# Will this change to a Trainium2 kernel pass its check?

The kernel runs 4 model parts in a row (moonenc, mixerb, ret350, qwenmoe) on the 8 cores of one Trainium2 chip. It is written with Tile and Bass and kept as a source tree under src/, which a build step joins into one file. The check builds it, runs it in the instruction-level simulator with the race detector on, and compares the outputs with a reference. The source before the change passes.

## The change

~~~diff
--- /dev/null
+++ b/src/moonenc/first.py
@@ -0,0 +1,78 @@
+from concourse import bass
+from src.common.mm import accumulate
+from src.common.norms import STATS, inv_sqrt
+from src.common.order import preload, warm
+from src.common.types import ACT, ALU, BF16, F32
+from src.moonenc.config import EPS, GOT, HEAD, KP, KT, TILES, TURNED, WIDTH
+from src.moonenc.qkv import rotate
+FLIP_BANKS, OUT_BANKS, WARM_BANK = (1, 2), (3, 4, 5), 6
+PARTS = (("k", 1), ("q", 0), ("v", 2))
+def load(ctx):
+    act, sp, ins = ctx.nc.scalar, ctx.nc.sync, ctx.ins
+    x, src = ctx.keep("f.x", [128, TILES, WIDTH], BF16), ins["moonenc_x"].rearrange("(k p) c -> p k c", p=128)
+    for j in range(TILES):
+        act.dma_start(out=x[:, j, :], in_=src[:, j, :])
+    w, core = ctx.keep("f.raw", [KP, KT, 3, HEAD], BF16), ctx.core(sp)
+    for name, z in PARTS:
+        sp.dma_start(out=w[:, :, z, :], in_=ins[f"moonenc_w_{name}"][0].rearrange("(k p) n -> p k n", p=KP)[:, :, bass.ds(core * HEAD, HEAD)])
+    gain = ctx.keep("f.gain", [KP, KT], BF16)
+    act.dma_start(out=gain[:], in_=ins["moonenc_g_a"][0].rearrange("(k p) -> p k", p=KP))
+    raw = ctx.keep("f.angles", [128, 2, TILES, TURNED // 2], BF16)
+    for j, key in enumerate(("moonenc_cos", "moonenc_sin")):
+        act.dma_start(out=raw[:, j], in_=ins[key].rearrange("(k p) n -> p k n", p=128))
+def tables(ctx):
+    pool, raw = ctx.nc.gpsimd, ctx.held("f.angles")
+    turn = ctx.keep("f.turn", [128, TILES, 2, TURNED // 2, 2], BF16)
+    for k in range(2):
+        pool.tensor_copy(turn[:, :, 0, :, k], raw[:, 0])
+        pool.tensor_scalar(turn[:, :, 1, :, k], raw[:, 1], -1.0 if k == 0 else 1.0, None, ALU.mult)
+def weights(ctx):
+    gain, raw = ctx.tile("f.gain32", [KP, KT], F32), ctx.held("f.raw")
+    ctx.nc.scalar.activation(gain[:], ctx.held("f.gain")[:], ACT.Copy)
+    w = ctx.keep("f.w", [KP, KT, 3, HEAD], BF16)
+    for k in range(KT):
+        ctx.nc.scalar.activation(w[:, k], raw[:, k], ACT.Copy, scale=gain[:, k : k + 1])
+class Tile:
+    def __init__(self, ctx, j):
+        self.ctx, self.nc, self.j, self.x = ctx, ctx.nc, j, ctx.held("f.x")[:, j, :]
+    def stats(self):
+        v, st = self.nc.vector, self.ctx.tile(f"f.stats{self.j}", [128, STATS + 3], F32)
+        v.bn_stats(st[:, :STATS], self.x)
+        v.bn_aggr(st[:, STATS : STATS + 2], st[:, :STATS])
+        self.mean, self.rstd = st[:, STATS : STATS + 1], st[:, STATS + 2 : STATS + 3]
+        inv_sqrt(self.ctx, self.rstd, st[:, STATS + 1 : STATS + 2], EPS)
+    def center(self):
+        v = self.nc.vector
+        self.h, self.diag = self.ctx.tile(f"f.h{self.j % 2}", [128, WIDTH], BF16), self.ctx.tile(f"f.diag{self.j % 2}", [128, 128], BF16)
+        v.tensor_scalar(self.h[:], self.x, self.mean, None, ALU.subtract)
+        v.tensor_scalar(self.diag[:], self.ctx.held("ident")[:], self.rstd, None, ALU.mult)
+    def flip(self):
+        ps = self.ctx.mem.bank("f.flip", FLIP_BANKS[self.j % 2], [KP, KT, 128], F32)
+        for k in range(KT):
+            accumulate(self.nc, ps[:, k, :], [(self.h[:, KP * k : KP * (k + 1)], self.diag[:])])
+        self.hT = self.ctx.tile(f"f.hT{self.j % 2}", [KP, KT, 128], BF16)
+        self.nc.scalar.activation(self.hT[:], ps[:], ACT.Copy)
+    def products(self):
+        w, got = self.ctx.held("f.w"), self.ctx.held("m.got")
+        ps = self.ctx.mem.bank("f.out", OUT_BANKS[self.j % 3], [128, GOT - 1], F32)
+        accumulate(self.nc, ps[:], [(self.hT[:, k, :], w[:, k].rearrange("p z d -> p (z d)")) for k in range(KT)])
+        out = got[:, self.j, : GOT - 1]
+        self.nc.scalar.activation(out, ps[:], ACT.Copy)
+        both = out[:, : 2 * HEAD].rearrange("p (z d) -> p z d", z=2)
+        rotate(self.ctx, both[:, :, :TURNED], self.ctx.held("f.turn")[:, self.j], f"f.t{self.j % 2}")
+def run(ctx):
+    tiles = [Tile(ctx, j) for j in range(TILES)]
+    preload(ctx, ACT.Exp)
+    weights(ctx)
+    tiles[0].stats()
+    tables(ctx)
+    for j in range(TILES + 1):
+        if j + 1 < TILES:
+            tiles[j + 1].stats()
+        if j < TILES:
+            tiles[j].center()
+            tiles[j].flip()
+        if j:
+            tiles[j - 1].products()
+        warm(ctx, WARM_BANK, 0.4)
+
--- a/src/moonenc/plan.py
+++ b/src/moonenc/plan.py
@@ -1,6 +1,7 @@
 from src.common.stream import rows
 from src.common.types import BF16
 from src.moonenc.config import GOT, HEADS, HEAD, HIDDEN, HT, KP, KT, LAYERS, OWN, TILES, TURNED, WIDTH
+GAINS = ((0, "m"), (1, "a"), (1, "m"))
 STAGES = ["start"] + [f"moonenc.{i}.{s}" for i in range(LAYERS) for s in ("qkv", "attend", "project", "mlp")] + ["moonenc.end"]
 def buffers():
     first, last = "start", "moonenc.end"
@@ -16,8 +17,8 @@
         "m.hT.up": KT * OWN * 2,
         "m.send": HEADS * 3 * HEAD * 2,
         "m.got": TILES * GOT * 2,
-        "m.t1": HEADS * TURNED * 2,
-        "m.t2": HEADS * TURNED * 2,
+        "m.t.1": HEADS * TURNED * 2,
+        "m.t.2": HEADS * TURNED * 2,
         "m.qT": TILES * 256,
         "m.kT": TILES * 256,
         "m.mixN": TILES * HEAD * 2,
@@ -26,13 +27,26 @@
     }
     for k in range(2):
         sizes |= {f"m.negmax{k}": 64, f"m.diag{k}": 256, f"m.prob{k}": TILES * 256, f"m.rec{k}": 64}
-    sizes |= {f"m.gain.{norm}{i}": WIDTH * 2 for norm in "am" for i in range(LAYERS)}
-    return {name: (size, first, last) for name, size in sizes.items()}
+    sizes |= {f"m.gain.{norm}{i}": WIDTH * 2 for i, norm in GAINS}
+    out = {name: (size, first, last) for name, size in sizes.items()}
+    at_start = {
+        "f.x": TILES * WIDTH * 2,
+        "f.raw": KT * 3 * HEAD * 2,
+        "f.w": KT * 3 * HEAD * 2,
+        "f.gain": 64,
+        "f.gain32": 64,
+        "f.angles": TILES * TURNED * 2,
+        "f.turn": TILES * 2 * TURNED * 2,
+    }
+    at_start |= {f"f.stats{j}": 64 for j in range(TILES)}
+    for k in range(2):
+        at_start |= {f"f.h{k}": WIDTH * 2, f"f.diag{k}": 256, f"f.hT{k}": KT * 256, f"f.t{k}.1": 2 * TURNED * 2, f"f.t{k}.2": 2 * TURNED * 2}
+    return out | {name: (size, first, first) for name, size in at_start.items()}
 def loads(i):
     out, stage = [], f"moonenc.{i}."
     def pick(ap):
         return ap[i]
-    for w in ("k", "q", "v"):
+    for w in ("k", "q", "v") if i else ():
         out += rows(stage + w, f"moonenc_w_{w}", KP, KT, WIDTH, stage + "qkv", BF16, pick)
     out += rows(stage + "o", "moonenc_w_o", KP, KT, WIDTH, stage + "project", BF16, pick)
     out += rows(stage + "up", "moonenc_w_up", KP, KT, HIDDEN, stage + "mlp", BF16, pick, lambda ins: ins["moonenc_b_up"][i : i + 1, :])
--- a/src/moonenc/qkv.py
+++ b/src/moonenc/qkv.py
@@ -18,11 +18,11 @@
         accumulate(nc, out[:], [(hT[:, k, :], w[f"moonenc.{i}.{name}"][:, k, :]) for k in range(KT)])
         made = nc.scalar.activation(send[:, :, z, :], out[:].rearrange("p (h e) -> p h e", e=HEAD), ACT.Copy)
         if z < 2:
-            rotate(ctx, send[:, :, z, :TURNED])
+            rotate(ctx, send[:, :, z, :TURNED], ctx.held("m.turn")[:], "m.t")
     ctx.net.scatter("got", send[:].rearrange("p h z e -> p h (z e)"), "R (k i) S d -> S (i R) k d", made, k=TILES)
-def rotate(ctx, x):
-    v, turn, shape = ctx.nc.vector, ctx.held("m.turn"), [OWN, HEADS, TURNED]
-    t1, t2 = ctx.tile("m.t1", shape, BF16), ctx.tile("m.t2", shape, BF16)
+def rotate(ctx, x, turn, tag):
+    v, shape = ctx.nc.vector, list(x.shape)
+    t1, t2 = ctx.tile(f"{tag}.1", shape, BF16), ctx.tile(f"{tag}.2", shape, BF16)
     cos, sin = (turn[:, j].rearrange("p n two -> p (n two)")[:, None, :].to_broadcast(shape) for j in range(2))
     pairs = lambda ap: ap.rearrange("p h (n two) -> p h n two", two=2)
     v.tensor_tensor(t1[:], x, cos, ALU.mult)
--- a/src/moonenc/start.py
+++ b/src/moonenc/start.py
@@ -1,44 +1,40 @@
-from src.common.order import warm
 from src.common.rows import own
-from src.common.types import ACT, ALU, BF16, F32
+from src.common.types import ACT, BF16, F32
 from src.moonenc.config import GOT, HEAD, KP, KT, LAYERS, OWN, TILES, TURNED, WIDTH
-X_BANK, WARM_BANK = 0, 7
-def load(ctx):
-    act, ins = ctx.nc.scalar, ctx.ins
+from src.moonenc.plan import GAINS
+X_BANK = 0
+def load_later(ctx):
+    core, ins = ctx.core(ctx.nc.sync), ctx.ins
     x = ctx.keep("m.x", [OWN, WIDTH], BF16)
-    act.dma_start(out=x[:], in_=own(ins["moonenc_x"], ctx.core(act)))
-    tile, src = gain(ctx, 0, "a")
-    act.dma_start(out=tile[:], in_=src)
+    out = [(x, x[:], own(ins["moonenc_x"], core))]
     raw = ctx.keep("m.turn.raw", [OWN, 2, TURNED // 2], BF16)
     for j, key in enumerate(("moonenc_cos", "moonenc_sin")):
-        act.dma_start(out=raw[:, j, :], in_=own(ins[key], ctx.core(act)))
+        out.append((raw, raw[:, j, :], own(ins[key], core)))
+    for i, norm in GAINS:
+        tile = ctx.keep(f"m.gain.{norm}{i}", [OWN, WIDTH], BF16)
+        out.append((tile, tile[:], ins[f"moonenc_g_{norm}"][i : i + 1, :].partition_broadcast(OWN)[:, 0, :]))
+    line = ctx.keep("m.line", [1, LAYERS, WIDTH], BF16)
+    return out + [(line, line[:], ins["moonenc_b_down"][None])]
+def open_round(ctx, i):
+    got = {"got": ctx.held("m.got")[:, :, : GOT - 1]} if i else {}
+    ctx.net.open(**got, mix=ctx.held("m.mix")[:].rearrange("p (r d) -> p r d", d=HEAD))
+def prepare(ctx):
+    nc = ctx.nc
+    for name in ("m.qT", "m.kT"):
+        nc.gpsimd.memset(ctx.keep(name, [128, TILES * 128], BF16)[:], 0.0)
+    nc.gpsimd.memset(ctx.keep("m.got", [128, TILES, GOT], BF16)[:, :, GOT - 1 :], 1.0)
     ctx.kept["m.hT.up"] = hT = ctx.tile("m.hT.up", [KP + 1, KT, OWN], BF16)
-    act.dma_start(out=hT[KP : KP + 1, 0, :], in_=ctx.held("ones")[:1, :OWN])
-def gain(ctx, i, norm):
-    return ctx.keep(f"m.gain.{norm}{i}", [OWN, WIDTH], BF16), ctx.ins[f"moonenc_g_{norm}"][i : i + 1, :].partition_broadcast(OWN)[:, 0, :]
-def load_later(ctx):
-    out = []
-    for i, norm in ((0, "m"), (1, "a"), (1, "m")):
-        tile, src = gain(ctx, i, norm)
-        out.append((tile, tile[:], src))
-    line = ctx.keep("m.line", [1, LAYERS, WIDTH], BF16)
-    return out + [(line, line[:], ctx.ins["moonenc_b_down"][None])]
-def open_round(ctx):
-    ctx.net.open(got=ctx.held("m.got")[:, :, : GOT - 1], mix=ctx.held("m.mix")[:].rearrange("p (r d) -> p r d", d=HEAD))
-def run(ctx):
-    nc, raw, x = ctx.nc, ctx.held("m.turn.raw"), ctx.held("m.x")
-    got = ctx.keep("m.got", [128, TILES, GOT], BF16)
-    nc.vector.memset(got[:, :, GOT - 1 :], 1.0)
-    for name in ("m.qT", "m.kT"):
-        nc.vector.memset(ctx.keep(name, [128, TILES * 128], BF16)[:], 0.0)
+    nc.scalar.dma_start(out=hT[KP : KP + 1, 0, :], in_=ctx.held("ones")[:1, :OWN])
     ctx.keep("m.mix", [OWN, WIDTH], BF16)
-    open_round(ctx)
+    open_round(ctx, 0)
+def residual(ctx):
     ident = ctx.held("ident")
     res = ctx.kept["m.res"] = ctx.mem.bank("m.res", X_BANK, [OWN, WIDTH], F32)
-    nc.tensor.matmul(res[:], ident[:OWN, :OWN], x[:], start=True, stop=False, skip_group_check=True)
-    warm(ctx, WARM_BANK, 1.0)
-    turn = ctx.keep("m.turn", [OWN, 2, TURNED // 2, 2], BF16)
+    ctx.nc.tensor.matmul(res[:], ident[:OWN, :OWN], ctx.held("m.x")[:], start=True, stop=False, skip_group_check=True)
+def turn(ctx):
+    nc, raw = ctx.nc, ctx.held("m.turn.raw")
+    both = ctx.keep("m.turn", [OWN, 2, TURNED // 2, 2], BF16)
     for k in range(2):
-        nc.scalar.activation(turn[:, 0, :, k], raw[:, 0, :], ACT.Copy)
-        nc.scalar.activation(turn[:, 1, :, k], raw[:, 1, :], ACT.Copy, scale=-1.0 if k == 0 else 1.0)
+        nc.scalar.activation(both[:, 0, :, k], raw[:, 0, :], ACT.Copy)
+        nc.scalar.activation(both[:, 1, :, k], raw[:, 1, :], ACT.Copy, scale=-1.0 if k == 0 else 1.0)
 
--- a/src/qwenmoe/attend.py
+++ b/src/qwenmoe/attend.py
@@ -72,5 +72,5 @@
         if k > 1 and k % HEADS == 1:
             j = ORDER[(k - 2) // HEADS]
             ctx.net.gather(f"mix{j}", mixT[:, j].rearrange("p a n -> p (a n)"), "R p c -> S p R c")
-    warm(ctx, WARM_BANK, 3.4)
+    warm(ctx, WARM_BANK, 2.8)
 
--- a/src/ret350/retain.py
+++ b/src/ret350/retain.py
@@ -28,7 +28,7 @@
     project(ctx, 0, part, first)
     project(ctx, 1, part, gated(ctx, 1, mix))
     ctx.net.scatter("parts", part[:].rearrange("p r m n -> p r (m n)"), "R p S c -> S p R c")
-    warm(ctx, WARM_BANK, 4.0)
+    warm(ctx, WARM_BANK, 2.6)
 def blend(ctx, t):
     sf, v = ctx.held("r.sf"), ctx.held("r.v")
     mix = ctx.mem.bank("r.mixps", MIX_BANKS[t], [128, HEAD_V], F32)
--- a/src/schedule.py
+++ b/src/schedule.py
@@ -5,44 +5,47 @@
 from src.common.stream import smalls, weave
 from src.common.types import ACT
 from src.mixerb import channels, end as mixerb_end, plan as mixerb_plan, prepare as mixerb_prepare, tokens
-from src.moonenc import attend as moonenc_attend, plan as moonenc_plan, qkv as moonenc_qkv, start as moonenc_start, tail as moonenc_tail
+from src.moonenc import attend as moonenc_attend, first as moonenc_first, plan as moonenc_plan, qkv as moonenc_qkv, start as moonenc_start, tail as moonenc_tail
 from src.qwenmoe import attend as qwenmoe_attend, plan as qwenmoe_plan, prepare as qwenmoe_prepare, project, qkv as qwenmoe_qkv
 from src.ret350 import end as ret350_end, fold, plan as ret350_plan, qkvg, retain, tables, tail
 STAGES = moonenc_plan.STAGES + mixerb_plan.STAGES + ret350_plan.STAGES + qwenmoe_plan.STAGES
-WINDOWS = (1.7, 2.4, 4.0, 2.8, 4.9, 1.0, 6.4, 5.6, 5.2, 99)
+WINDOWS = (3.6, 4.0, 2.8, 4.9, 1.0, 6.4, 5.6, 5.2, 99)
 def start(c):
     consts.make(c)
+    moonenc_first.load(c)
+    moonenc_start.prepare(c)
+    c.stream.window("start", WINDOWS[0])
+    warm(c, 7, 3.2)
+    moonenc_first.run(c)
     mixerb_prepare.clear(c)
     qwenmoe_prepare.clear(c)
-    c.core(c.nc.sync)
-    moonenc_start.load(c)
-    c.stream.window("start", WINDOWS[0])
-    warm(c, 7, 2.6)
-    moonenc_start.run(c)
 def moonenc(c):
     for i in range(2):
-        moonenc_qkv.run(c, i)
-        c.stream.window(f"moonenc.{i}.attend", WINDOWS[1 + 2 * i])
         if i:
+            moonenc_qkv.run(c, i)
+            c.stream.window("moonenc.1.attend", WINDOWS[2])
             vectors.turn(c)
             tables.rotation(c)
             tables.gaps(c)
-        warm(c, 7, 2.2)
+            warm(c, 7, 2.2)
         moonenc_attend.run(c, i)
-        c.stream.window(f"moonenc.{i}.project", WINDOWS[2 + 2 * i])
+        c.stream.window(f"moonenc.{i}.project", WINDOWS[1 + 2 * i])
         if i:
             tables.decay(c)
+        else:
+            moonenc_start.residual(c)
+            moonenc_start.turn(c)
         preload(c, ACT.Gelu_apprx_tanh)
         warm(c, 7, 1.9)
         moonenc_tail.project(c, i)
-        tokens.open_round(c) if i else moonenc_start.open_round(c)
+        tokens.open_round(c) if i else moonenc_start.open_round(c, 1)
         moonenc_tail.mlp(c, i)
 def mixerb(c):
     tokens.norm(c)
-    c.stream.window("mixerb.tokens", WINDOWS[5])
+    c.stream.window("mixerb.tokens", WINDOWS[4])
     qwenmoe_prepare.tables(c)
     tokens.run(c)
-    c.stream.window("mixerb.up", WINDOWS[6])
+    c.stream.window("mixerb.up", WINDOWS[5])
     mixerb_end.open_round(c)
     channels.residual(c)
     channels.hidden(c)
@@ -52,21 +55,21 @@
     qwenmoe_qkv.clear(c)
     mixerb_end.run(c)
 def ret350(c):
-    c.stream.window("ret350.qkvg", WINDOWS[7])
+    c.stream.window("ret350.qkvg", WINDOWS[6])
     fold.run(c, "kq")
     mixerb_end.natural(c)
     qkvg.run(c)
     retain.open_round(c)
     retain.run(c)
     store(c, 1)
-    c.stream.window("ret350.project", WINDOWS[8])
+    c.stream.window("ret350.project", WINDOWS[7])
     tail.residual(c)
     tail.project(c)
     ret350_end.open_round(c)
     tail.hidden(c)
     ret350_end.run(c)
 def qwenmoe(c):
-    c.stream.window("qwenmoe.qkv", WINDOWS[9])
+    c.stream.window("qwenmoe.qkv", WINDOWS[8])
     ret350_end.natural(c)
     for name in "kqv":
         qwenmoe_prepare.fold(c, name, (4, 5, 6, 7))
@@ -83,8 +86,8 @@
     buffers = consts.buffers(STAGES[0], STAGES[-1]) | vectors.buffers(STAGES[0], STAGES[-1])
     buffers |= moonenc_plan.buffers() | mixerb_plan.buffers() | ret350_plan.buffers() | qwenmoe_plan.buffers()
     first, second = moonenc_plan.loads(0), moonenc_plan.loads(1)
-    early = smalls(4, moonenc_start.load_later) + smalls(5, vectors.load) + smalls(4, tables.load)
-    loads = first[:2] + weave(first[2:], early) + weave(second, smalls(8, mixerb_prepare.load) + smalls(6, qwenmoe_prepare.load))
+    early = smalls(7, moonenc_start.load_later) + smalls(5, vectors.load) + smalls(4, tables.load)
+    loads = weave(first, early) + weave(second, smalls(8, mixerb_prepare.load) + smalls(6, qwenmoe_prepare.load))
     loads += mixerb_plan.loads() + ret350_plan.loads() + qwenmoe_plan.loads()
     ctx = Ctx(tc, ins, outs, STAGES, buffers, loads)
     with ctx.stack, tc.manual_schedule():
~~~

## Review

Nothing has been printed yet beyond the change itself, which adds src/moonenc/first.py and moves the first projection there. Which files make up src/, so that the memory code can be found?

~~~text
$ wc -l src/*
    1 src/NAME
  206 src/build.py
   48 src/common/arena.py
   18 src/common/consts.py
   30 src/common/ctx.py
   39 src/common/exchange.py
   21 src/common/flip.py
    7 src/common/fold.py
   23 src/common/mlp.py
    4 src/common/mm.py
   59 src/common/norms.py
   12 src/common/order.py
   12 src/common/results.py
    7 src/common/rows.py
   11 src/common/softmax.py
  101 src/common/stream.py
    3 src/common/types.py
   22 src/common/vectors.py
   20 src/main.py
   39 src/mixerb/channels.py
    8 src/mixerb/config.py
   26 src/mixerb/end.py
   41 src/mixerb/plan.py
   20 src/mixerb/prepare.py
   43 src/mixerb/tokens.py
   68 src/moonenc/attend.py
   10 src/moonenc/config.py
   39 src/moonenc/plan.py
   30 src/moonenc/qkv.py
   43 src/moonenc/start.py
   37 src/moonenc/tail.py
   75 src/qwenmoe/attend.py
    9 src/qwenmoe/config.py
   38 src/qwenmoe/plan.py
   56 src/qwenmoe/prepare.py
   16 src/qwenmoe/project.py
   41 src/qwenmoe/qkv.py
   11 src/ret350/config.py
   26 src/ret350/end.py
   15 src/ret350/fold.py
   55 src/ret350/plan.py
   72 src/ret350/qkvg.py
   54 src/ret350/retain.py
   43 src/ret350/tables.py
   30 src/ret350/tail.py
   92 src/schedule.py
 1681 total
~~~

The list shows 44 source files besides NAME and build.py, with memory likely in src/common/arena.py, 48 lines, and the change adding one more. How does src/common/arena.py place a buffer of a given name and size, what does it reuse, and how does it hand out PSUM banks?

~~~text
$ cat -n src/common/arena.py | sed -n '1,48p'
1	from concourse import bass
2	SBUF_BYTES = 192 * 1024 - 512
3	BANK_BYTES = 2048
4	BANKS = 8
5	ALIGN = 64
6	def round_up(n, to=ALIGN):
7	    return -(-n // to) * to
8	def pack(buffers, place):
9	    placed, top = [], 0
10	    for name, (size, first, last) in sorted(buffers.items(), key=lambda b: (-b[1][0], b[0])):
11	        size, lo, hi = round_up(size), place[first], place[last]
12	        assert lo <= hi, name
13	        at = 0
14	        for start, end, _ in sorted((s, e, n) for s, e, a, b, n in placed if a <= hi and lo <= b):
15	            if at + size <= start:
16	                break
17	            at = max(at, end)
18	        placed.append((at, at + size, lo, hi, name))
19	        top = max(top, at + size)
20	    return {n: s for s, _, _, _, n in placed}, top
21	class Arena:
22	    def __init__(self, tc, stack, stages, buffers):
23	        self.nc = tc.nc
24	        self.place = {name: k for k, name in enumerate(stages)}
25	        self.buffers = buffers
26	        self.offsets, self.work_bytes = pack(buffers, self.place)
27	        self.ring_bytes = (SBUF_BYTES - self.work_bytes) // ALIGN * ALIGN
28	        self.sbuf = stack.enter_context(tc.tile_pool(name="arena", bufs=1))
29	        self.psum = stack.enter_context(tc.tile_pool(name="banks", bufs=1, space=bass.MemoryType.PSUM))
30	        self.count = 0
31	    def _name(self, name):
32	        self.count += 1
33	        return f"{name.replace('.', '_')}_{self.count}"
34	    def tile(self, name, shape, dtype):
35	        size = bytes_of(shape, dtype)
36	        assert size <= round_up(self.buffers[name][0]), (name, size)
37	        return self.sbuf.tile(shape, dtype, name=self._name(name), offset=self.offsets[name])
38	    def ring_tile(self, name, shape, dtype, at):
39	        assert at + bytes_of(shape, dtype) <= self.ring_bytes, name
40	        return self.sbuf.tile(shape, dtype, name=self._name(name), offset=self.work_bytes + at)
41	    def bank(self, name, bank, shape, dtype):
42	        assert bank * BANK_BYTES + bytes_of(shape, dtype) <= BANKS * BANK_BYTES, name
43	        return self.psum.tile(shape, dtype, name=self._name(name), offset=bank * BANK_BYTES)
44	def bytes_of(shape, dtype):
45	    n = 4 if "32" in str(dtype) else 2
46	    for s in shape[1:]:
47	        n *= s
48	    return n
~~~

The change removes m.gain.a0, renames m.t1 and m.t2, and adds buffers that live in the stage start. What sizes and stage spans does src/moonenc/plan.py hold today, against which the added ones must fit?

~~~text
$ cat -n src/moonenc/plan.py | sed -n '1,39p'
1	from src.common.stream import rows
2	from src.common.types import BF16
3	from src.moonenc.config import GOT, HEADS, HEAD, HIDDEN, HT, KP, KT, LAYERS, OWN, TILES, TURNED, WIDTH
4	STAGES = ["start"] + [f"moonenc.{i}.{s}" for i in range(LAYERS) for s in ("qkv", "attend", "project", "mlp")] + ["moonenc.end"]
5	def buffers():
6	    first, last = "start", "moonenc.end"
7	    sizes = {
8	        "m.x": WIDTH * 2,
9	        "m.line": LAYERS * WIDTH * 2,
10	        "m.turn": 2 * TURNED * 2,
11	        "m.turn.raw": TURNED * 2,
12	        "m.stats": 64,
13	        "m.diag": 256,
14	        "m.h": WIDTH * 2,
15	        "m.hT": KT * OWN * 2,
16	        "m.hT.up": KT * OWN * 2,
17	        "m.send": HEADS * 3 * HEAD * 2,
18	        "m.got": TILES * GOT * 2,
19	        "m.t1": HEADS * TURNED * 2,
20	        "m.t2": HEADS * TURNED * 2,
21	        "m.qT": TILES * 256,
22	        "m.kT": TILES * 256,
23	        "m.mixN": TILES * HEAD * 2,
24	        "m.mix": WIDTH * 2,
25	        "m.hid": HT * OWN * 2,
26	    }
27	    for k in range(2):
28	        sizes |= {f"m.negmax{k}": 64, f"m.diag{k}": 256, f"m.prob{k}": TILES * 256, f"m.rec{k}": 64}
29	    sizes |= {f"m.gain.{norm}{i}": WIDTH * 2 for norm in "am" for i in range(LAYERS)}
30	    return {name: (size, first, last) for name, size in sizes.items()}
31	def loads(i):
32	    out, stage = [], f"moonenc.{i}."
33	    def pick(ap):
34	        return ap[i]
35	    for w in ("k", "q", "v"):
36	        out += rows(stage + w, f"moonenc_w_{w}", KP, KT, WIDTH, stage + "qkv", BF16, pick)
37	    out += rows(stage + "o", "moonenc_w_o", KP, KT, WIDTH, stage + "project", BF16, pick)
38	    out += rows(stage + "up", "moonenc_w_up", KP, KT, HIDDEN, stage + "mlp", BF16, pick, lambda ins: ins["moonenc_b_up"][i : i + 1, :])
39	    return out + rows(stage + "down", "moonenc_w_down", 128, HT, WIDTH, stage + "mlp", BF16, pick)
~~~

The added code uses WIDTH, HEAD, KP, KT, TILES, TURNED, GOT and EPS. What values does src/moonenc/config.py give them?

~~~text
$ cat -n src/moonenc/config.py | sed -n '1,10p'
1	NAME = "moonenc"
2	LAYERS = 2
3	ROWS, OWN, TILES = 640, 80, 5
4	WIDTH, HEADS, HEAD = 416, 8, 52
5	KP, KT = 104, 4
6	HIDDEN, HT = 1664, 13
7	TURNED = 32
8	SCALE = 0.138675049
9	EPS = 1e-5
10	GOT = 3 * HEAD + 1
~~~

Config gives WIDTH 416, HEAD 52, TILES 5, TURNED 32. Open hazards: token order, buffers of later stages overlapping the f. tiles, round 0 without got. Which rows does own select, and where are collectives opened?

~~~text
$ grep -rnE 'def own|rearrange\("\(|net\.(open|scatter|gather|to_first)|return ap|bass\.ds' src
src/qwenmoe/project.py:13:        ctx.net.to_first(f"out{j}", lambda rank: [(every[:, rank, :], own[:])])
src/qwenmoe/prepare.py:12:            out.append((raw, raw[:, j, :, a, :], ctx.ins[key].rearrange("(k p) n -> p k n", p=128)))
src/qwenmoe/attend.py:12:    ctx.net.open(residual=residual[:], y2=all_rows(ctx, 2), **mixes, **results)
src/qwenmoe/attend.py:74:            ctx.net.gather(f"mix{j}", mixT[:, j].rearrange("p a n -> p (a n)"), "R p c -> S p R c")
src/mixerb/end.py:11:    ctx.net.open(y0=all_rows(ctx, 0), **halves, y1=all_rows(ctx, 1))
src/mixerb/end.py:17:        return unit, lambda: ctx.net.gather(f"x{h}", unit[:].rearrange("p k n -> p (k n)"), "R p c -> S p R c")
src/mixerb/tokens.py:10:    ctx.net.open(got=ctx.keep("x.got", [128, TILES, SLICE], BF16)[:], mix=ctx.keep("x.mix", [OWN, 8, SLICE], BF16)[:])
src/mixerb/tokens.py:22:    ctx.net.scatter("got", h[:], "R (k i) (S c) -> S (i R) k c", made, k=TILES)
src/mixerb/tokens.py:39:    ctx.net.scatter("mix", back[:], "R (i S) k c -> S (k i) R c", made, S=8)
src/ret350/retain.py:10:    ctx.net.open(parts=ctx.keep("r.parts", [128, 8, KT, 32], BF16)[:].rearrange("p r m n -> p r (m n)"))
src/ret350/retain.py:30:    ctx.net.scatter("parts", part[:].rearrange("p r m n -> p r (m n)"), "R p S c -> S p R c")
src/ret350/end.py:9:    ctx.net.open(x=ctx.keep("q.x", [128, 8, KT, NEXT], BF16)[:].rearrange("p r k n -> p r (k n)"))
src/ret350/end.py:13:    send = lambda: ctx.net.gather("x", unit[:].rearrange("p k n -> p (k n)"), "R p c -> S p R c")
src/ret350/end.py:24:    ctx.net.scatter("residual", own[OWN - NEXT :].rearrange("p a c -> p (a c)"), "R (k i) (S c) -> S (i R) k c", k=NEXT_TILES)
src/ret350/tables.py:12:        out.append((raw, raw[:, j], ctx.ins[key].rearrange("(k p) n -> p k n", p=128)))
src/ret350/tables.py:18:    out.append((lead, lead[:], ahead[bass.ds(half(ctx, nc.sync), 1)].rearrange("a p k -> (a p) k")))
src/ret350/tables.py:28:        nc.vector.tensor_copy(own[:, j], table[:, j, :, bass.ds(half(ctx, nc.vector) * 32, 32)])
src/ret350/qkvg.py:39:    nc.vector.tensor_copy(own[:, fs[0] : fs[-1] + 1], by_tile[:, :, :, bass.ds(half(ctx, nc.vector) * 32, 32)])
src/common/stream.py:42:            src = pick(ins[key]).rearrange("(k p) n -> p k n", p=kp)
src/common/results.py:8:    every = ctx.held(f"y{index}.rows")[:, :].rearrange("(j r) c -> r j c", r=CORES)
src/common/results.py:9:    ctx.net.to_first(f"y{index}", lambda rank: [(every[rank], own)])
src/common/rows.py:4:def own(ap, core):
src/common/rows.py:5:    return ap.rearrange("(j r) c -> r j c", r=CORES)[bass.ds(core, 1)].rearrange("a j c -> (a j) c")
src/common/rows.py:6:def own_line(ap, core):
src/common/rows.py:7:    return ap.rearrange("(j r) -> r j", r=CORES)[bass.ds(core, 1)]
src/common/vectors.py:10:        src = ctx.ins[key].rearrange("(a z n) -> z a n", a=2, z=2) if n == 2 else ctx.ins[key].rearrange("(k p) -> k p", p=128)
src/moonenc/start.py:27:    ctx.net.open(got=ctx.held("m.got")[:, :, : GOT - 1], mix=ctx.held("m.mix")[:].rearrange("p (r d) -> p r d", d=HEAD))
src/moonenc/plan.py:34:        return ap[i]
src/moonenc/attend.py:68:    ctx.net.scatter("mix", head.out[:], "R (i S) k d -> S (k i) R d", head.made, S=8)
src/moonenc/qkv.py:22:    ctx.net.scatter("got", send[:].rearrange("p h z e -> p h (z e)"), "R (k i) S d -> S (i R) k d", made, k=TILES)
~~~

own takes token j*8+core; the scatter at src/moonenc/qkv.py line 22 puts row k*16+i of core R at partition i*8+R of tile k, token k*128+i*8+R, which equals the natural order of the change. Which early loads do ret350 tables declare in src/ret350/tables.py?

~~~text
$ cat -n src/ret350/tables.py | sed -n '1,43p'
1	import numpy as np
2	from concourse import bass, mybir
3	from src.common.types import ACT, ALU, BF16, F32
4	from src.ret350.config import HALF, K_SCALE, OWN, PAIRS, ROWS, TILES
5	BANK = 6
6	def half(ctx, engine):
7	    return ctx.core(engine) % 2
8	def load(ctx):
9	    nc, out = ctx.nc, []
10	    raw = ctx.keep("r.raw", [128, 2, TILES, PAIRS], BF16)
11	    for j, key in enumerate(("ret350_cos", "ret350_sin")):
12	        out.append((raw, raw[:, j], ctx.ins[key].rearrange("(k p) n -> p k n", p=128)))
13	    rate = ctx.keep("r.rate", [128, 1], BF16)
14	    out.append((rate, rate[:], ctx.ins["ret350_log_decay"][:].partition_broadcast(128)))
15	    place = np.arange(ROWS).reshape(TILES, 16, 8).transpose(2, 0, 1).reshape(TILES, 128).T
16	    ahead = nc.inline_tensor(np.ascontiguousarray(np.stack([e * HALF - place for e in range(2)]).astype(np.float32)), name="first_query_minus_key")
17	    lead = ctx.keep("r.lead", [128, TILES], F32)
18	    out.append((lead, lead[:], ahead[bass.ds(half(ctx, nc.sync), 1)].rearrange("a p k -> (a p) k")))
19	    return out
20	def rotation(ctx):
21	    nc, raw = ctx.nc, ctx.held("r.raw")
22	    table, own = ctx.keep("r.cs", [128, 2, 8, OWN], BF16), ctx.keep("r.cs.own", [128, 2, 8, 32], BF16)
23	    for j in range(2):
24	        ps = ctx.mem.bank("r.turned", BANK, [128, TILES, 128], BF16)
25	        for k in range(TILES):
26	            nc.tensor.transpose(ps[:, k, :], raw[:, j, k, :], ctx.held("ident")[:])
27	        nc.scalar.activation(table[:, j].rearrange("p r (k i) -> p r k i", k=TILES), ps[:].rearrange("p k (i r) -> p r k i", r=8), ACT.Copy)
28	        nc.vector.tensor_copy(own[:, j], table[:, j, :, bass.ds(half(ctx, nc.vector) * 32, 32)])
29	def gaps(ctx):
30	    nc, v, lead = ctx.nc, ctx.nc.vector, ctx.held("r.lead")
31	    gap, keep = ctx.keep("r.gap2", [128, TILES, HALF], F32), ctx.keep("r.keep", [128, TILES, HALF], BF16)
32	    count = ctx.tile("r.gap", [128, HALF], mybir.dt.int32)
33	    nc.gpsimd.iota(count[:].rearrange("p (r j i) -> p r j i", r=8, j=2), pattern=[[1, 8], [128, 2], [8, 16]], base=0, channel_multiplier=0)
34	    for k in range(TILES):
35	        v.tensor_scalar(gap[:, k, :], count[:], lead[:, k : k + 1], None, ALU.add)
36	    v.tensor_scalar(keep[:], gap[:], 0.0, K_SCALE, ALU.is_ge, ALU.mult)
37	def decay(ctx):
38	    nc, v, gap, fade = ctx.nc, ctx.nc.vector, ctx.held("r.gap2"), ctx.keep("r.fade", [128, TILES, HALF], F32)
39	    rate = ctx.tile("r.rate32", [128, 1], F32)
40	    v.tensor_copy(rate[:], ctx.held("r.rate")[:])
41	    v.tensor_scalar(gap[:], gap[:], 0.0, None, ALU.max)
42	    nc.scalar.activation(fade[:], gap[:], ACT.Exp, scale=rate[:])
43	    v.tensor_tensor(fade[:], fade[:], ctx.held("r.keep")[:], ALU.mult)
~~~

ret350 tables keep r.raw, r.rate and r.lead, each filled by the early loads. From which stage to which do the r. tiles live in src/ret350/plan.py?

~~~text
$ cat -n src/ret350/plan.py | sed -n '1,55p'
1	from src.common.stream import rows
2	from src.common.types import BF16
3	from src.ret350.config import FT, HALF, HEAD_K, HEAD_V, HIDDEN, HT, KT, OWN, PAIRS, ROWS, TILES, WIDTH
4	STAGES = ["ret350." + s for s in ("qkvg", "retain", "gate", "project", "up", "down", "end")]
5	TABLES, FOLD = "moonenc.1.qkv", "ret350.qkvg"
6	GAPS, DECAY = "moonenc.0.attend", "moonenc.1.attend"
7	def buffers():
8	    tables, fold, (qkvg, retain, gate, project, up, down, end) = TABLES, FOLD, STAGES
9	    out = {
10	        "r.cs": (2 * ROWS * 2, tables, qkvg),
11	        "r.cs.own": (2 * HALF * 2, tables, qkvg),
12	        "r.raw": (2 * TILES * PAIRS * 2, "start", tables),
13	        "r.gap": (HALF * 4, GAPS, GAPS),
14	        "r.gap2": (TILES * HALF * 4, GAPS, DECAY),
15	        "r.fade": (TILES * HALF * 4, DECAY, retain),
16	        "r.keep": (TILES * HALF * 2, GAPS, DECAY),
17	        "r.rate": (64, "start", DECAY),
18	        "r.rate32": (64, DECAY, DECAY),
19	        "r.lead": (64, "start", GAPS),
20	        "r.fold.q": (FT * HEAD_K * 2, fold, qkvg),
21	        "r.fold.k": (FT * HEAD_K * 2, fold, qkvg),
22	        "r.x0": (4 * FT * OWN * 2, "mixerb.tokens", qkvg),
23	        "r.x1": (4 * FT * OWN * 2, "mixerb.tokens", qkvg),
24	        "r.xq": (FT * HALF * 2, qkvg, gate),
25	        "r.xv": (FT * ROWS * 2, qkvg, qkvg),
26	        "r.kb": (2 * ROWS * 2, qkvg, qkvg),
27	        "r.qb": (2 * HALF * 2, qkvg, qkvg),
28	        "r.rot": (4 * ROWS * 2, qkvg, qkvg),
29	        "r.qT": (2 * HALF * 2, qkvg, retain),
30	        "r.kT": (2 * ROWS * 2, qkvg, retain),
31	        "r.v": (TILES * HEAD_V * 2, qkvg, retain),
32	        "r.sg": (2 * HEAD_V * 2, retain, gate),
33	        "r.tanh": (HEAD_V * 2, retain, gate),
34	        "r.sf": (TILES * HALF * 2, retain, retain),
35	        "r.part": (KT * HALF * 2, retain, gate),
36	        "r.parts": (KT * HALF * 2, qkvg, project),
37	        "r.sq": (KT * OWN * 2, project, end),
38	        "r.rstd": (64, project, end),
39	        "r.diag": (256, project, end),
40	        "r.near": (KT * OWN * 2, up, end),
41	        "r.hT": (KT * OWN * 2, up, up),
42	        "r.hid": (HT * OWN * 2, up, down),
43	        "y2.T": (KT * OWN * 2, "qwenmoe.qkv", "qwenmoe.qkv"),
44	        "y2.unit": (KT * 32 * 2, end, end),
45	        "y2.own": (2 * WIDTH * 2, "qwenmoe.qkv", "qwenmoe.qkv"),
46	    }
47	    for k in range(2):
48	        out |= {f"r.stats{k}": (64, retain, gate), f"r.mg{k}": (HEAD_V * 2, retain, gate), f"r.mgdiag{k}": (256, retain, gate), f"r.mgT{k}": (4 * 256, retain, gate)}
49	    return out
50	def loads():
51	    fold, (qkvg, retain, gate, project, up, down, _) = FOLD, STAGES
52	    def matrix(name, kt, cols, last):
53	        return rows("ret350." + name, "ret350_w_" + name, 128, kt, cols, last, BF16)
54	    out = matrix("k", KT, HEAD_K, fold) + matrix("q", KT, HEAD_K, fold) + matrix("v", KT, HEAD_V, qkvg) + matrix("g", KT, HEAD_V, gate)
55	    return out + matrix("o", 4, WIDTH, gate) + matrix("up", KT, HIDDEN, up) + matrix("down", HT, WIDTH, down)
~~~

Whether a tile of a later stage is placed over the f. tiles is open. Which x. buffers in src/mixerb/plan.py begin at start, and which at a later stage that could share bytes with an f. tile?

~~~text
$ cat -n src/mixerb/plan.py | sed -n '1,41p'
1	from src.common.stream import rows
2	from src.common.types import BF16
3	from src.mixerb.config import HIDDEN, HT, KT, OWN, SLICE, TILES, TOKEN_HIDDEN, TT, WIDTH
4	STAGES = ["mixerb." + s for s in ("norm", "tokens", "up", "down", "end")]
5	LINES = (("b_tu", "mixerb_b_tu0", TOKEN_HIDDEN), ("b_c", "mixerb_b_c0", WIDTH), ("b_up", "mixerb_b_c0up", HIDDEN), ("b_down", "mixerb_b_c0down", WIDTH))
6	def buffers():
7	    norm, tokens, up, down, end = STAGES
8	    start, project = "start", "moonenc.1.project"
9	    return {
10	        "x.gain": (3 * WIDTH * 2, start, up),
11	        "x.lines": (sum(n for _, _, n in LINES) * 2, start, down),
12	        "x.btd": (OWN * 2, start, up),
13	        "x.t": (WIDTH * 2, norm, norm),
14	        "x.h": (WIDTH * 2, norm, norm),
15	        "x.stats": (128, norm, up),
16	        "x.diag": (256, up, end),
17	        "x.got": (TILES * SLICE * 2, project, tokens),
18	        "x.uT": (TT * SLICE * 2, tokens, tokens),
19	        "x.back": (TILES * SLICE * 2, tokens, tokens),
20	        "x.mix": (WIDTH * 2, project, up),
21	        "x.keep": (WIDTH * 2, norm, up),
22	        "x.x1": (WIDTH * 2, up, up),
23	        "x.h2": (WIDTH * 2, up, up),
24	        "x.hT": (KT * OWN * 2, up, up),
25	        "x.hid": (HT * OWN * 2, up, down),
26	        "x.sq": (KT * OWN * 2, end, end),
27	        "x.rstd": (64, end, end),
28	        "x.near": (KT * 64 * 2, end, end),
29	        "y1.T": (KT * OWN * 2, end, "ret350.project"),
30	        "y1.unit0": (KT // 2 * 64 * 2, end, end),
31	        "y1.unit1": (KT // 2 * 64 * 2, end, end),
32	        "y1.own": (WIDTH * 2, "ret350.qkvg", "ret350.qkvg"),
33	    }
34	def loads():
35	    _, tokens, up, down, _ = STAGES
36	    return (
37	        rows("mixerb.tu", "mixerb_w_tu0", 128, TILES, TOKEN_HIDDEN, tokens, BF16)
38	        + rows("mixerb.td", "mixerb_w_td0", 128, TT, 640, tokens, BF16)
39	        + rows("mixerb.up", "mixerb_w_c0up", 128, KT, HIDDEN, up, BF16)
40	        + rows("mixerb.down", "mixerb_w_c0down", 128, HT, WIDTH, down, BF16)
41	    )
~~~

Small loads of vectors come between first-layer weights in both versions. Which tiles, sizes and stages does src/common/vectors.py use?

~~~text
$ cat -n src/common/vectors.py | sed -n '1,22p'
1	from src.common.types import BF16, F32
2	ROWS = {"ret350_g_a": 8, "ret350_g_m": 8, "qwenmoe_g_a": 16, "qwenmoe_b_q": 2, "qwenmoe_b_k": 2}
3	COUNT = sum(ROWS.values())
4	BANK = 6
5	def buffers(first, last):
6	    return {"vectors.rows": (256, first, first), "vectors": (COUNT * 4, first, last)}
7	def load(ctx):
8	    rows, at, out = ctx.keep("vectors.rows", [COUNT, 128], BF16), 0, []
9	    for key, n in ROWS.items():
10	        src = ctx.ins[key].rearrange("(a z n) -> z a n", a=2, z=2) if n == 2 else ctx.ins[key].rearrange("(k p) -> k p", p=128)
11	        dst = rows[at : at + n].rearrange("z (a n) -> z a n", a=2) if n == 2 else rows[at : at + n]
12	        out.append((rows, dst, src))
13	        at += n
14	    return out
15	def turn(ctx):
16	    ps = ctx.mem.bank("vectors", BANK, [128, COUNT], BF16)
17	    ctx.nc.tensor.transpose(ps[:], ctx.held("vectors.rows")[:], ctx.held("ident")[:COUNT, :COUNT])
18	    all_columns, at = ctx.tile("vectors", [128, COUNT], F32), 0
19	    ctx.nc.vector.tensor_copy(all_columns[:], ps[:])
20	    for key, n in ROWS.items():
21	        ctx.kept[key] = all_columns[:, at : at + n]
22	        at += n
~~~

r.lead is declared until moonenc.0.attend yet read after rotation. Which sizes do the configs give, for the packing?

~~~text
$ grep -rnE '^[A-Z_0-9, ]*(ROWS|OWN|TILES|WIDTH|HEAD|HEADS|KT|HT|FT|HALF|PAIRS|SLICE|TT|HIDDEN|COLS|NEXT|HEAD_K|HEAD_V|MASKED)(,[A-Z_0-9, ]*)? = ' src
src/main.py:2:ALL, HEADS = ("core_a", "core_b", "hbm"), ("core_a", "core_b")
src/qwenmoe/config.py:1:ROWS, OWN, TILES = 256, 32, 2
src/qwenmoe/config.py:2:WIDTH = 2048
src/qwenmoe/config.py:3:FT = 8
src/qwenmoe/config.py:4:HEADS, HEAD, HALF = 2, 128, 64
src/qwenmoe/config.py:5:COLS = 256
src/qwenmoe/config.py:8:MASKED = -1e30
src/mixerb/config.py:1:OWN, TILES = 80, 5
src/mixerb/config.py:2:WIDTH, KT = 768, 6
src/mixerb/config.py:4:SLICE = 96
src/mixerb/config.py:5:TOKEN_HIDDEN, TT = 384, 3
src/mixerb/config.py:6:HIDDEN, HT = 3072, 24
src/ret350/config.py:1:ROWS, OWN, TILES = 512, 64, 4
src/ret350/config.py:2:WIDTH, KT = 1024, 8
src/ret350/config.py:3:FROM, FT = 768, 6
src/ret350/config.py:5:HEAD_K, HEAD_V = 256, 512
src/ret350/config.py:6:PAIRS = 128
src/ret350/config.py:7:HALF = 256
src/ret350/config.py:8:HIDDEN, HT = 2048, 16
src/common/stream.py:4:FLIGHT = 2.4e6
src/common/vectors.py:2:ROWS = {"ret350_g_a": 8, "ret350_g_m": 8, "qwenmoe_g_a": 16, "qwenmoe_b_q": 2, "qwenmoe_b_k": 2}
src/moonenc/config.py:3:ROWS, OWN, TILES = 640, 80, 5
src/moonenc/config.py:4:WIDTH, HEADS, HEAD = 416, 8, 52
src/moonenc/config.py:5:KP, KT = 104, 4
src/moonenc/config.py:6:HIDDEN, HT = 1664, 13
~~~

The mixerb and ret350 plans are printed, so the packing still lacks the qwenmoe part. Which sizes and spans does src/qwenmoe/plan.py declare in full, above all those that live during start?

~~~text
$ cat -n src/qwenmoe/plan.py | sed -n '1,38p'
1	from src.common.stream import rows
2	from src.common.types import BF16
3	from src.qwenmoe.config import COLS, FT, HEAD, HEADS, OWN, ROWS, TILES, WIDTH
4	STAGES = ["qwenmoe." + s for s in ("qkv", "attend", "project", "end")]
5	TABLES, FOLD = "mixerb.up", "ret350.end"
6	def buffers():
7	    tables, fold, (qkv, attend, project, end) = TABLES, FOLD, STAGES
8	    out = {
9	        "q.raw": (2 * TILES * 128 * 2, "start", "mixerb.tokens"),
10	        "q.b_v": (COLS * 2, "start", qkv),
11	        "q.cs": (2 * ROWS * 2, "mixerb.tokens", qkv),
12	        "q.token": (2 * TILES * 4, "start", tables),
13	        "q.count": (2 * ROWS * 4, tables, tables),
14	        "q.mask": (2 * TILES * ROWS * 2, tables, attend),
15	        "q.gain": (2 * FT * 256, tables, qkv),
16	        "q.fold.q": (FT * COLS * 2, fold, qkv),
17	        "q.fold.k": (FT * COLS * 2, fold, qkv),
18	        "q.fold.v": (FT * COLS * 2, fold, qkv),
19	        "q.x": (8 * FT * OWN * 2, "ret350.up", qkv),
20	        "q.xv": (FT * ROWS * 2, qkv, qkv),
21	        "q.kq": (2 * 2 * ROWS * 2, qkv, qkv),
22	        "q.rot": (4 * 2 * ROWS * 2, qkv, qkv),
23	        "q.qT": (2 * ROWS * 2, qkv, attend),
24	        "q.kT": (HEADS * 2 * ROWS * 2, tables, attend),
25	        "q.v": (TILES * HEADS * (HEAD + 1) * 2, qkv, attend),
26	        "q.mixT": (HEADS * ROWS * 2, attend, attend),
27	        "q.res": (TILES * COLS * 2, qkv, project),
28	    }
29	    for k in range(TILES):
30	        out |= {f"q.mix{k}": (8 * HEADS * 128 * 2, qkv, project), f"y3.own{k}": (COLS * 2, project, end), f"y3.all{k}": (WIDTH * 2, qkv, end)}
31	    for k in range(2):
32	        out |= {f"q.negmax{k}": (64, attend, attend), f"q.diag{k}": (256, attend, attend), f"q.prob{k}": (512, attend, attend), f"q.rec{k}": (64, attend, attend), f"q.mixN{k}": (HEAD * 2, attend, attend)}
33	    return out
34	def loads():
35	    fold, (qkv, attend, project, _) = FOLD, STAGES
36	    def matrix(name, last):
37	        return rows("qwenmoe." + name, "qwenmoe_w_" + name, 128, 2 * FT, COLS, last, BF16)
38	    return matrix("k", fold) + matrix("q", fold) + matrix("v", fold) + matrix("o", project)
~~~

The first stage reads ident and ones through held, and consts buffers also weigh in the packing. Which engine makes each in src/common/consts.py and how large are they?

~~~text
$ cat -n src/common/consts.py | sed -n '1,18p'
1	from src.common.types import ALU, BF16, F32
2	BUFFERS = {"ident": 256, "ones": 256, "ones32": 512, "neg_half": 64, "twos": 64, "zero": 1024, "preload": 64}
3	def buffers(first, last):
4	    return {name: (size, first, last) for name, size in BUFFERS.items()}
5	def make(ctx):
6	    v, pool = ctx.nc.vector, ctx.nc.gpsimd
7	    zero = ctx.keep("zero", [128, 512], BF16)
8	    v.memset(zero[:], 0.0)
9	    ones = ctx.keep("ones", [128, 128], BF16)
10	    v.memset(ones[:], 1.0)
11	    ident = ctx.keep("ident", [128, 128], BF16)
12	    pool.affine_select(out=ident[:], in_=ones[:], pattern=[[-1, 128]], compare_op=ALU.is_equal, fill=0.0, base=0, channel_multiplier=1)
13	    half = ctx.keep("neg_half", [128, 1], F32)
14	    v.memset(half[:], -0.5)
15	    twos = ctx.keep("twos", [128, 1], BF16)
16	    v.memset(twos[:], 2.0)
17	    ones32 = ctx.keep("ones32", [64, 128], F32)
18	    v.memset(ones32[:], 1.0)
~~~

By the printed sizes the offsets do collide: pack puts r.lead at 43776, inside r.cs at 42240 to 44288, written before gaps reads r.lead. What Tile does when a replaced tile is accessed again stays unread. Does the build refuse the late read as a cycle of waits, or does the simulator report it?

## Verdict

1. The change adds f. tiles living in stage start, and pack (src/common/arena.py, lines 8-20) places by size and declared stages.
2. r.lead is declared start to moonenc.0.attend, r.cs from moonenc.1.qkv (src/ret350/plan.py, lines 6, 10, 19), so they may share bytes. Yet in layer 1 rotation writes r.cs before gaps reads r.lead (src/ret350/tables.py, lines 27, 35).
3. By the printed sizes r.cs lies at 42240 to 44288 in both versions. Before, r.lead fitted at 21760, clear of r.cs. Now f.raw, f.turn and f.gain fill 20800 to 22784; f.h1, f.diag1, vectors.rows, three f.t tiles and f.stats fill 41728 to 43776, and r.lead lands at 43776, inside r.cs.
4. The r.cs write likely waits for release of r.lead, whose reader on nc.vector stands behind the copy of r.cs (line 28): a cycle. Tile's rule was not read, so a bad read stays possible.
5. Closed: token order agrees (src/common/rows.py, line 5; src/moonenc/qkv.py, line 22).
6. Open, weighed lower: the collective opened with mix alone.

Forecast: deadlock.

## The check

~~~text
tile_stack_moonenc_mixerb_ret350_qwenmoe.py: 45 modules, 1611 lines
E   concourse.bass_interp.DeadlockException: Deadlock detected!
E   Tile r_turned_191_900 (needed by I-901, InstMatmult from src/ret350/tables.py:26) is waiting for a slot of tag 'offset=12288 bytes=2048 bufs=1 align_bytes=32' of pool 'banks' (bufs=1); all of that tag's slots are held by r_turned_190_891.
E   Tile r_cs_188_889 (needed by I-896, InstActivation from src/ret350/tables.py:27) is waiting for a slot of tag 'offset=42240 bytes=2048 bufs=1 align_bytes=32' of pool 'arena' (bufs=1); live tiles on the bytes of that tag's free slots: r_lead_32_159.
E   If the tiles on a line above must be live at the same time, raise bufs= for their tag or give some of them another tag.
E   If tiles on the same bytes must be live at the same time, give one of them other bytes, for example with offset= or a larger ring window.
Core 0 deadlocked waiting for tile slot r_turned_191_900 (space=PSUM, bytes=262144, tag=Some("offset=12288 bytes=2048 bufs=1 align_bytes=32_banks_98")) in I-901
Core 0 deadlocked waiting for tile slot r_cs_188_889 (space=SB, bytes=262144, tag=Some("offset=42240 bytes=2048 bufs=1 align_bytes=32_arena_95")) in I-896
(cores stuck: [0]; every core's waits and its program are in check.log)
1 failed
~~~

## Finding the cause

The build answered the question: Tile stops the build with a deadlock, with r_cs_188_889 at offset 42240 held back by r_lead_32_159. This patch extends the declared life of r.lead to moonenc.1.attend, where gaps reads it. Does the changed kernel then build and match the reference?

The message names r_cs_188_889, needed by the activation at src/ret350/tables.py line 27, waiting for the bytes at 42240 on which r_lead_32_159 is live. src/ret350/plan.py line 19 ends r.lead at GAPS, moonenc.0.attend, but src/schedule.py calls rotation and gaps in layer 1, where gaps reads r.lead at line 35 after rotation has allocated r.cs at line 22. r.cs starts at moonenc.1.qkv, so pack lets the two share bytes. The f. tiles, live in stage start, fill the hole near 21760 that r.lead had and push it to 43776, inside r.cs. The activation waits for the reader in gaps, which stands on nc.vector behind the copy of r.cs at line 28. The r_turned wait follows, as that activation reads r_turned_190_891.

~~~diff
--- a/src/ret350/plan.py
+++ b/src/ret350/plan.py
@@ -16,7 +16,7 @@
         "r.keep": (TILES * HALF * 2, GAPS, DECAY),
         "r.rate": (64, "start", DECAY),
         "r.rate32": (64, DECAY, DECAY),
-        "r.lead": (64, "start", GAPS),
+        "r.lead": (64, "start", DECAY),
         "r.fold.q": (FT * HEAD_K * 2, fold, qkvg),
         "r.fold.k": (FT * HEAD_K * 2, fold, qkvg),
         "r.x0": (4 * FT * OWN * 2, "mixerb.tokens", qkvg),
~~~

With r.lead declared to moonenc.1.attend, pack must keep it off r.cs and r.cs.own, so the activation should find its bytes free and the cycle should be gone. The build likely completes, and the eight cores likely pass the race detector and match the reference, with the local layer-0 projection and its wider first window kept.

~~~text
tile_stack_moonenc_mixerb_ret350_qwenmoe.py: 45 modules, 1611 lines
Relative error of output 0 in the simulator: 5.863e-03
Relative error of output 1 in the simulator: 6.733e-03
Relative error of output 2 in the simulator: 9.588e-03
Relative error of output 3 in the simulator: 1.041e-02
1 passed
~~~

## Why

The build failed on shared bytes. src/ret350/plan.py declared r.lead only to moonenc.0.attend, while src/schedule.py calls rotation and then gaps in layer 1. By the printed sizes the added f. tiles move r.lead from 21760 to 43776, inside r.cs at 42240 to 44288. The message shows r_cs_188_889 waiting for bytes on which r_lead_32_159 is live. In src/ret350/tables.py the nc.vector reads of r.lead (line 35) follow the nc.vector copy of r.cs (line 28), which needs the waiting activation (line 27); the message does not print this link. Extending r.lead to moonenc.1.attend was the one edit, and the check then passed.

The declared life of r.lead that ended before its last read did no harm while r.lead lay clear of r.cs, failed when they shared bytes, and the version with the longer life passed.

Read before the verdict: src/common/arena.py:1-48, src/moonenc/plan.py:1-39, src/moonenc/config.py:1-10, src/ret350/tables.py:1-43, src/ret350/plan.py:1-55, src/mixerb/plan.py:1-41, src/common/vectors.py:1-22, src/qwenmoe/plan.py:1-38, src/common/consts.py:1-18.
